# Will this change to a Trainium2 kernel pass its check?

The kernel runs 3 model parts in a row (vitl, musicgen, llama1b) on the 8 cores of one Trainium2 chip. It is written with Tile and Bass and kept as a source tree under src/, which a build step joins into one file. The check builds it, runs it in the instruction-level simulator with the race detector on, and compares the outputs with a reference. The source before the change passes.

## The change

~~~diff
--- a/src/common/consts.py
+++ b/src/common/consts.py
@@ -4,7 +4,7 @@
 NEG = -(2.0 ** 100)
 TABLE, _END = arena.stack(arena.CONSTS, [
     ("ident", [128, 128], BF), ("mask_qk", [128, 128], BF), ("mask_kq", [128, 128], BF), ("ones", [128, 64], BF),
-    ("picks", [128, NT, 64], BF), ("half2", [2, 2, 64], BF), ("sel8", [8, 4, 2, 64], BF), ("minus3", [3, 3, 128], BF),
+    ("picks", [128, NT, 64], BF), ("half2", [2, 2, 64], BF), ("sel8", [8, 8, 48], BF), ("minus3", [3, 3, 128], BF),
     ("minus8", [8, 8, 128], BF), ("pick16", [128, 32], BF), ("odd", [128, 2, 32], BF), ("neghalf", [128, 1], FP), ("zeros", [128, 512], BF)])
 assert _END <= arena.STATE
 def diagonal(nc, t, pattern, value):
@@ -22,7 +22,7 @@
     diagonal(nc, c["minus3"][:], [[-1, 3], [0, 128]], -1.0)
     diagonal(nc, c["half2"][:], [[-1, 2], [0, 64]], 1.0)
     diagonal(nc, c["minus8"][:], [[-1, 8], [0, 128]], -1.0)
-    diagonal(nc, c["sel8"][:], [[-1, 4], [-4, 2], [0, 64]], 1.0)
+    diagonal(nc, c["sel8"][:], [[-1, 8], [0, 48]], 1.0)
     for q, name in ((1, "mask_qk"), (-1, "mask_kq")):
         t = g.affine_select(c[name][:], c[name][:], [[-q, 128]], ALU.is_ge, NEG, base=0, channel_multiplier=q)
     t.then_inc(s.gp, 1)
--- a/src/common/norm_rows.py
+++ b/src/common/norm_rows.py
@@ -1,6 +1,6 @@
 from src.common import warm
-from src.common.shapes import ALU, HALF, OWN
-PIECE_TILES = ((0, 1, 4, 5), (2, 3, 6, 7))
+from src.common.shapes import ALU, OWN, half
+PIECE_TILES = ((0, 1, 2, 3), (4, 5, 6, 7))
 def run(k, n, src, ready, eps, gain, shift, mine, vectors=()):
     nc, sb, s = k.nc, k.sb, k.s
     st, mv, hg, scale = (sb[c] for c in ("stats", "mv", "hg", "scale"))
@@ -18,7 +18,8 @@
     v.wait_ge(s.dve, n.dve + 3)
     v.tensor_copy(mv[up, 0:1], mv[low, 0:1]).then_inc(s.dve, 1)
     v.wait_ge(s.dve, n.dve + 4)
-    v.scalar_tensor_tensor(hg[:], src, mv[:, 0:1], gain, ALU.subtract, ALU.mult).then_inc(s.dve, 1)
+    by_tile = lambda t: t.rearrange("r (c k) -> r c k", k=8)
+    v.scalar_tensor_tensor(hg[:].rearrange("r (k c) -> r c k", k=8), by_tile(src), mv[:, 0:1], by_tile(gain), ALU.subtract, ALU.mult).then_inc(s.dve, 1)
     v.wait_ge(s.gp, n.gp + 2)
     v.tensor_copy(mv[up, 3:4], mv[low, 3:4]).then_inc(s.dve, 1)
     v.wait_ge(s.dve, n.dve + 6)
@@ -28,17 +29,17 @@
     nc.gpsimd.wait_ge(s.gp, n.gp + 1)
     nc.gpsimd.tensor_tensor(mv[low, 3:4], mv[low, 2:3], sb["neghalf"][low, :], ALU.pow).then_inc(s.gp, 1)
     for a in range(2):
-        nc.tensor.matmul(k.ps[:, 1 + a, 0:256], lhsT=shift, rhs=sb["sel8"][:, 2 * a : 2 * a + 2, :, :].rearrange("q k n l -> q (k n l)"), start=True, stop=False)
+        nc.tensor.matmul(k.ps[:, 1 + a, 0:192], lhsT=shift, rhs=sb["sel8"][:, 4 * a : 4 * a + 4, :].rearrange("q k l -> q (k l)"), start=True, stop=False)
     warm.idle(k, 6)
     nc.tensor.wait_ge(s.dve, n.dve + 7)
-    for a in range(2):
-        for b in range(2):
-            at = 128 * (2 * a + b)
-            t = nc.tensor.matmul(k.ps[:, 1 + a, 128 * b : 128 * b + 128], lhsT=hg[:, at : at + 128], rhs=scale[:], start=False, stop=b == 1)
-        t.then_inc(s.pe, 1)
+    for kk in range(8):
+        for h in range(2):
+            t = nc.tensor.matmul(k.ps[half(h), 1 + kk // 4, OWN * (kk % 4) : OWN * (kk % 4) + OWN], lhsT=hg[:, 64 * kk : 64 * kk + 64],
+                                 rhs=scale[:, 64 * h : 64 * h + OWN], start=False, stop=kk % 4 == 3)
+        if kk % 4 == 3:
+            t.then_inc(s.pe, 1)
     def out(a):
-        return (mine[:, 4 * a : 4 * a + 4, :].rearrange("p (n b) l -> p b n l", n=2),
-                k.ps[:, 1 + a, 0:256].rearrange("p (b n l) -> p b n l", b=2, n=2)[:, :, :, :OWN])
+        return mine[:, 4 * a : 4 * a + 4, :].rearrange("p k l -> p (k l)"), k.ps[:, 1 + a, 0:192]
     nc.scalar.wait_ge(s.pe, n.pe + 1)
     nc.scalar.copy(*out(0)).then_inc(s.act, 1)
     v.wait_ge(s.pe, n.pe + 2)
--- a/src/common/stream.py
+++ b/src/common/stream.py
@@ -15,10 +15,17 @@
             k.nc.sync.wait_ge(k.s.load[n % RING], 16 * (n // RING))
         k.nc.sync.dma_start(out=dst, in_=src).then_inc(k.s.load[n % RING], 16)
 def vectors(k, engine, batch, pairs):
+    with k.nc.allow_non_contiguous_dma("a few hundred strided elements"):
+        start(k, engine, batch, pairs)
+def start(k, engine, batch, pairs):
     for dst, src in pairs:
         engine.dma_start(out=dst, in_=src).then_inc(k.s.vec[batch], 16)
 def tiles(w):
     return w.rearrange("(k p) m -> p k m", p=128)
+def runs(w):
+    if w.shape[0] == 1024:
+        return w.rearrange("(p k) m -> p k m", k=8)
+    return w.rearrange("(s p k) m -> p s k m", p=128, k=8)
 def parts(first, dst, src, count):
     step = dst.shape[1] // count
     return [Load(first + a, dst[:, step * a : step * a + step, :], src[:, step * a : step * a + step, :]) for a in range(count)]
--- a/src/llama1b/norm.py
+++ b/src/llama1b/norm.py
@@ -1,10 +1,10 @@
 from src.common import exchange, warm
 from src.common.sems import L_AG
-from src.common.shapes import ALU
+from src.common.shapes import ALU, half
 from src.llama1b import config as cfg
 def gain(k, n):
     nc, sb, s = k.nc, k.sb, k.s
-    nc.tensor.wait_ge(s.vec[cfg.VEC], 16)
+    nc.tensor.wait_ge(s.vec[cfg.VEC], 32)
     turned = k.ps[:, 2, :].bitcast(sb["gv"][:].dtype)[:, 0:16]
     nc.tensor.transpose(turned, sb["gv"][:], sb["ident"][:16, :16]).then_inc(s.pe, 1)
     nc.vector.wait_ge(s.pe, n.pe + 1)
@@ -16,6 +16,7 @@
     up, low = slice(64, 128), slice(0, 64)
     v = nc.vector
     v.wait_ge(s.act, n.act)
+    nc.scalar.wait_ge(s.act, n.act)
     v.bn_stats(st[:, 0:6], y1[:]).then_inc(s.dve, 1)
     v.wait_ge(s.dve, n.dve + 1)
     v.tensor_copy(st[low, 6:12], st[up, 0:6]).then_inc(s.dve, 1)
@@ -31,14 +32,17 @@
     v.tensor_copy(mv[up, 3:4], mv[low, 3:4]).then_inc(s.dve, 1)
     v.wait_ge(s.dve, n.dve + 6)
     v.tensor_scalar(sb["scale"][:, 0:32].rearrange("p (h t) -> p h t", h=2), sb["odd"][:, :, :16], mv[:, 3:4], None, ALU.mult).then_inc(s.dve, 1)
+    nc.scalar.copy(sb["y1p"][:].rearrange("r (k c) -> r c k", k=8), y1[:].rearrange("r (c k) -> r c k", k=8)).then_inc(s.act, 1)
     warm.idle(k, 6)
+    nc.tensor.wait_ge(s.act, n.act + 1)
     nc.tensor.wait_ge(s.dve, n.dve + 7)
-    for q in range(4):
-        t = nc.tensor.matmul(k.ps[:, 1, 32 * q : 32 * q + 32], lhsT=y1[:, 128 * q : 128 * q + 128], rhs=sb["scale"][:, 0:32], start=True, stop=True)
+    for kk in range(8):
+        for h in range(2):
+            t = nc.tensor.matmul(k.ps[half(h), 1, 16 * kk : 16 * kk + 16], lhsT=sb["y1p"][:, 64 * kk : 64 * kk + 64], rhs=sb["scale"][:, 16 * h : 16 * h + 16], start=True, stop=True)
     t.then_inc(s.pe, 1)
     nc.scalar.wait_ge(s.pe, n.pe + 1)
-    nc.scalar.copy(sb["lh"][:].rearrange("p (h q) t -> p q h t", h=2), k.ps[:, 1, 0:128].rearrange("p (q h t) -> p q h t", q=4, h=2)).then_inc(s.act, 1)
-    nc.gpsimd.wait_ge(s.act, n.act + 1)
+    nc.scalar.copy(sb["lh"][:].rearrange("p k t -> p (k t)"), k.ps[:, 1, 0:128]).then_inc(s.act, 1)
+    nc.gpsimd.wait_ge(s.act, n.act + 2)
     exchange.gather(k, sb["lhall"][:].rearrange("p r k t -> p r (k t)"), sb["lh"][:].rearrange("p k t -> p (k t)"), s.lh, L_AG, "R p f -> S p R f")
-    return n._replace(pe=n.pe + 1, act=n.act + 1, dve=n.dve + 7, gp=n.gp + 1)
+    return n._replace(pe=n.pe + 1, act=n.act + 2, dve=n.dve + 7, gp=n.gp + 1)
 
--- a/src/llama1b/plan.py
+++ b/src/llama1b/plan.py
@@ -1,20 +1,24 @@
 from src.common import arena, plan
 from src.common.arena import BF, FP, KB
 from src.common.shapes import CORES, HALF, KT
-from src.common.stream import parts, tiles
+from src.common.stream import parts, runs, tiles
 from src.llama1b import config as cfg
 WEIGHTS = {
     "l_wgate": ([128, 16, 1024], BF, 0), "l_wup": ([128, 16, 1024], BF, 32 * KB), "l_wdn": ([128, 8, 2048], BF, 64 * KB)}
 FRONT, FRONT_END = arena.stack(plan.LAYERS, [
-    ("lh", [128, KT, 16], BF), ("lhall", [128, CORES, KT, 16], BF), ("lh0", [128, CORES, KT, 16], BF), ("lh1", [128, CORES, KT, 16], BF),
+    ("lh", [128, KT, 16], BF), ("y1p", [128, HALF], BF), ("lhall", [128, CORES, KT, 16], BF), ("lh0", [128, CORES, KT, 16], BF), ("lh1", [128, CORES, KT, 16], BF),
     ("sl", [128, 8, 128], BF), ("hidT", [128, 8, 128], BF), ("fin", [128, HALF], BF)])
 BACK, BACK_END = arena.stack(plan.TABLE["q2"][2], [("lpart", [128, 2048], BF), *((f"y2_{c}", [128, HALF], BF) for c in range(cfg.CHUNKS))])
 assert BACK_END <= plan.TABLE["rec"][2]
 GAIN, END = arena.stack(plan.LAYERS + 21 * KB, [("gv", [16, 128], BF), ("gcol", [128, 16], FP)])
 TABLE = WEIGHTS | FRONT | BACK | GAIN
 def loads(k):
-    rows = ((cfg.GATE, "l_wgate", "gate"), (cfg.UP, "l_wup", "up"), (cfg.DOWN, "l_wdn", "down"))
-    return [x for at, name, c in rows for x in parts(at, k.sb[name][:], tiles(k.io["llama1b_w_" + c]), 8)]
+    sb, io, out = k.sb, k.io, []
+    for at, name, c in ((cfg.GATE, "l_wgate", "gate"), (cfg.UP, "l_wup", "up")):
+        for h in range(2):
+            out += parts(at + 4 * h, sb[name][:, 8 * h : 8 * h + 8, :], runs(io["llama1b_w_" + c])[:, h], 4)
+    return out + parts(cfg.DOWN, sb["l_wdn"][:], tiles(io["llama1b_w_down"]), 8)
 def vectors(k):
-    return [(k.sb["gv"][:], k.io["llama1b_g_m"].rearrange("(k p) -> k p", p=128))]
+    gain = k.io["llama1b_g_m"].rearrange("(s p k) -> s k p", s=2, k=8)
+    return [(k.sb["gv"][8 * h : 8 * h + 8, :], gain[h]) for h in range(2)]
 
--- a/src/musicgen/plan.py
+++ b/src/musicgen/plan.py
@@ -2,7 +2,7 @@
 from src.common.arena import BF, KB
 from src.common.plan import LAYERS
 from src.common.shapes import CORES, D, HALF, KT, NT, OWN
-from src.common.stream import Load, parts, tiles
+from src.common.stream import Load, parts, runs, tiles
 from src.musicgen import config as cfg
 WEIGHTS = {
     "m_wck": ([128, cfg.MK, 128], BF, 38 * KB), "m_wcv": ([128, cfg.MK, 128], BF, 38 * KB + 1536),
@@ -22,14 +22,14 @@
             Load(cfg.MEM, sb["mem"][:], io["musicgen_mem"])]
 def loads(k):
     sb, io = k.sb, k.io
-    some = lambda at, c, count: parts(at, sb["m_w" + c][:], tiles(io["musicgen_w_" + {"dn": "down"}.get(c, c)]), count)
-    out = [Load(cfg.WQ + j, sb["m_w" + c][:], tiles(io["musicgen_w_" + c])) for j, c in enumerate("qkv")]
+    some = lambda at, c, count: parts(at, sb["m_w" + c][:], (runs if c in ("cq", "up") else tiles)(io["musicgen_w_" + {"dn": "down"}.get(c, c)]), count)
+    out = [Load(cfg.WQ + j, sb["m_w" + c][:], runs(io["musicgen_w_" + c])) for j, c in enumerate("qkv")]
     return out + some(cfg.WO, "o", 4) + some(cfg.WCQ, "cq", 4) + some(cfg.WCO, "co", 4) + some(cfg.WUP, "up", 2) + some(cfg.WDN, "dn", 2)
 def vectors(k):
     io, sb, out = k.io, k.sb, []
     for i, c in enumerate("acm"):
         gain = io["musicgen_g_" + c].rearrange("(n f) -> n f", n=2)
         out += [(sb[f"gain{i + 1}"][64 * h : 64 * h + 64, :], gain[h : h + 1, :].broadcast_to([64, HALF])) for h in range(2)]
-        out.append((sb[f"shift{i + 1}"][:], io["musicgen_b_" + c].rearrange("(k p) -> k p", p=128)))
+        out.append((sb[f"shift{i + 1}"][:], io["musicgen_b_" + c].rearrange("(p k) -> k p", k=8)))
     return out
 
--- a/src/musicgen/source.py
+++ b/src/musicgen/source.py
@@ -22,8 +22,7 @@
     nc.gpsimd.wait_ge(s.pe, n.pe)
     nc.gpsimd.memset(sb["cmix"][:, 384:], 0.0)
     nc.gpsimd.memset(sb["cq"][:], 0.0).then_inc(s.gp, 1)
-    nc.gpsimd.wait_ge(s.dve, n.dve + 1)
-    nc.gpsimd.wait_ge(s.ag[1], 16)
-    exchange.gather(k, sb["kv"][:], sb["kvmine"][:], s.kv, MISC, "R p a m -> S p R a m")
     return n._replace(pe=n.pe + 2, act=n.act + 1, dve=n.dve + 1, gp=n.gp + 1)
+def send(k):
+    exchange.gather(k, k.sb["kv"][:], k.sb["kvmine"][:], k.s.kv, MISC, "R p a m -> S p R a m")
 
--- a/src/schedule.py
+++ b/src/schedule.py
@@ -49,23 +49,24 @@
         n = m_norm.run(k, n)
         mlp.emptied(k, 0)
         nc.gpsimd.wait_ge(s.ag[3], 16)
+        m_source.send(k)
         outputs.send(k, "y0", "y0all", s.rows[0])
         for which, count in ((V_MIX, 16), (V_AG, 32), (V_RS, 48)):
             nc.gpsimd.wait_ge(s.sent[which], count)
         nc.gpsimd.memset(k.sb["y1all"][:], 0.0).then_inc(s.gp, 1)
         n = n._replace(gp=n.gp + 1)
-        stream.issue(k, w[27:33], after=[(s.sent[M_AG], 32)])
+        stream.issue(k, w[27:32], after=[(s.sent[M_AG], 32)])
         n = m_attention.run(k, n)
         warm.idle(k, 5)
         outputs.await_rows(k, s.rows[0], s.stored[0])
-        stream.issue(k, w[33:42], after=[(s.sent[M_MIX], 16)])
+        stream.issue(k, w[32:41], after=[(s.sent[M_MIX], 16)])
         n = m_project.run(k, n)
         n = m_cross.queries(k, n)
         n = m_cross.run(k, n)
         n = m_project_cross.run(k, n)
-        stream.issue(k, w[42:46], after=[(s.sent[M_AG2], 32)])
+        stream.issue(k, w[41:45], after=[(s.sent[M_AG2], 32)])
         n = m_mlp.run(k, n)
-        stream.issue(k, w[46:49], after=[(s.sent[M_RS], 48)])
+        stream.issue(k, w[45:47], after=[(s.sent[M_RS], 48)])
         stream.vectors(k, nc.sync, l_cfg.VEC, l_plan.vectors(k))
         n = m_out.run(k, n)
         close(k, n)
@@ -79,7 +80,7 @@
         n = l_norm.gain(k, n)
         nc.gpsimd.wait_ge(s.lh, 16)
         outputs.send(k, "y1", "y1all", s.rows[1])
-        stream.issue(k, w[49:60], after=[(s.sent[L_AG], 16)])
+        stream.issue(k, w[47:60], after=[(s.sent[L_AG], 16)])
         outputs.await_rows(k, s.rows[1], s.stored[1])
         warm.idle(k, 6)
         n = l_gate_up.run(k, n)
--- a/src/vitl/plan.py
+++ b/src/vitl/plan.py
@@ -2,7 +2,7 @@
 from src.common.arena import BF, FP, KB
 from src.common.plan import LAYERS
 from src.common.shapes import D, HALF, KT, NT, T
-from src.common.stream import Load, parts, tiles
+from src.common.stream import Load, parts, runs, tiles
 from src.vitl import config as cfg
 WEIGHTS = {
     "v_wq": ([128, KT, 128], BF, 0), "v_wk": ([128, KT, 128], BF, 2 * KB), "v_wv": ([128, KT, 128], BF, 4 * KB),
@@ -20,7 +20,7 @@
     out = [Load(cfg.X + i, sb["x"][:, i, :], io["vitl_x"][128 * i : 128 * i + 128, :]) for i in range(NT)]
     out += [Load(cfg.WQ + j, sb["v_w" + c][:], tiles(io["vitl_w_" + c])) for j, c in enumerate("qkv")]
     out += parts(cfg.WO, sb["v_wo"][:], tiles(io["vitl_w_o"]), 4)
-    return out + parts(cfg.WUP, sb["v_wup"][:], tiles(io["vitl_w_up"]), 2) + parts(cfg.WDN, sb["v_wdn"][:], tiles(io["vitl_w_down"]), 2)
+    return out + parts(cfg.WUP, sb["v_wup"][:], runs(io["vitl_w_up"]), 2) + parts(cfg.WDN, sb["v_wdn"][:], tiles(io["vitl_w_down"]), 2)
 def vectors_in(k):
     vp, io = k.sb["vp"], k.io
     row = lambda v: v.rearrange("(k p) -> k p", p=128)
@@ -30,6 +30,6 @@
     io, sb = k.io, k.sb
     gain = io["vitl_g_m"].rearrange("(n f) -> n f", n=2)
     out = [(sb["gain0"][64 * n : 64 * n + 64, :], gain[n : n + 1, :].broadcast_to([64, HALF])) for n in range(2)]
-    out.append((sb["shift0"][:], io["vitl_b_m"].rearrange("(k p) -> k p", p=128)))
+    out.append((sb["shift0"][:], io["vitl_b_m"].rearrange("(p k) -> k p", k=8)))
     return out + [(sb["v_" + c][:], io["vitl_b_" + d].rearrange("(n f) -> n f", n=2)) for c, d in (("bo", "o"), ("bdn", "down"))]
 
~~~

## Review

The diff moves the kv gather into a new function send of src/musicgen/source.py, called from src/schedule.py, shifts the stream slices in src/schedule.py and permutes the feature order of several weights. This look reads src/schedule.py, which holds two hunks of the diff: what stands ahead of each issue and gather, on which engine, and which waits guard them?

~~~text
$ cat -n src/schedule.py | sed -n '22,100p'
22	        stream.issue(k, w[0:8])
23	        n = consts.build(k, n)
24	        stream.issue(k, w[8:16])
25	        stream.vectors(k, nc.sync, v_cfg.VEC_MID, v_plan.vectors_mid(k))
26	        nc.tensor.wait_ge(s.dve, 1)
27	        warm.idle(k, 24)
28	        n = v_norm.run(k, n)
29	        stream.vectors(k, nc.gpsimd, v_cfg.VEC_OWN, own_rows(k))
30	        nc.gpsimd.wait_ge(s.vec[v_cfg.VEC_OWN], 96)
31	        nc.gpsimd.wait_ge(s.pe, n.pe)
32	        exchange.tell(k, s.entered, release=[k.sb["x"][:], k.sb["xn"][:]])
33	        stream.issue(k, w[16:17], after=[(s.pe, n.pe)])
34	        n = v_attention.run(k, n)
35	        warm.idle(k, 4)
36	        stream.issue(k, w[17:21], after=[(s.sent[V_MIX], 16)])
37	        n = v_project.run(k, n)
38	        n = m_source.run(k, n)
39	        stream.issue(k, w[21:24], after=[(s.sent[V_AG], 32)])
40	        stream.vectors(k, nc.sync, m_cfg.VEC, m_plan.vectors(k))
41	        n = v_mlp.run(k, n)
42	        stream.issue(k, w[24:27], after=[(s.sent[V_RS], 48)])
43	        n = v_out.run(k, n)
44	        close(k, n)
45	    return n
46	def musicgen(k, n, w):
47	    nc, s = k.nc, k.s
48	    with section(k, "musicgen", s.done[1], [(s.stored[0], "y0all")]):
49	        n = m_norm.run(k, n)
50	        mlp.emptied(k, 0)
51	        nc.gpsimd.wait_ge(s.ag[3], 16)
52	        outputs.send(k, "y0", "y0all", s.rows[0])
53	        for which, count in ((V_MIX, 16), (V_AG, 32), (V_RS, 48)):
54	            nc.gpsimd.wait_ge(s.sent[which], count)
55	        nc.gpsimd.memset(k.sb["y1all"][:], 0.0).then_inc(s.gp, 1)
56	        n = n._replace(gp=n.gp + 1)
57	        stream.issue(k, w[27:33], after=[(s.sent[M_AG], 32)])
58	        n = m_attention.run(k, n)
59	        warm.idle(k, 5)
60	        outputs.await_rows(k, s.rows[0], s.stored[0])
61	        stream.issue(k, w[33:42], after=[(s.sent[M_MIX], 16)])
62	        n = m_project.run(k, n)
63	        n = m_cross.queries(k, n)
64	        n = m_cross.run(k, n)
65	        n = m_project_cross.run(k, n)
66	        stream.issue(k, w[42:46], after=[(s.sent[M_AG2], 32)])
67	        n = m_mlp.run(k, n)
68	        stream.issue(k, w[46:49], after=[(s.sent[M_RS], 48)])
69	        stream.vectors(k, nc.sync, l_cfg.VEC, l_plan.vectors(k))
70	        n = m_out.run(k, n)
71	        close(k, n)
72	    return n
73	def llama1b(k, n, w):
74	    nc, s = k.nc, k.s
75	    chunks = range(l_cfg.CHUNKS)
76	    with section(k, "llama1b", s.done[2], [(s.stored[1], "y1all")] + [(s.stored[2 + c], f"y2_{c}") for c in chunks]):
77	        n = l_norm.run(k, n)
78	        mlp.emptied(k, m_cfg.REDUCE)
79	        n = l_norm.gain(k, n)
80	        nc.gpsimd.wait_ge(s.lh, 16)
81	        outputs.send(k, "y1", "y1all", s.rows[1])
82	        stream.issue(k, w[49:60], after=[(s.sent[L_AG], 16)])
83	        outputs.await_rows(k, s.rows[1], s.stored[1])
84	        warm.idle(k, 6)
85	        n = l_gate_up.run(k, n)
86	        n = l_down.run(k, n)
87	        for c in chunks:
88	            nc.gpsimd.wait_ge(s.fin[c], 16)
89	            nc.gpsimd.nop().then_inc(s.stored[2 + c], 1)
90	        for which, count in ((MISC, 80), (M_AG, 32), (M_MIX, 16), (M_AG2, 32), (M_RS, 48), (L_AG, 16), (L_RS, 64), (L_FIN, 64), (ROWS, 2 * outputs.SENT)):
91	            nc.gpsimd.wait_ge(s.sent[which], count)
92	        close(k, n)
93	    return n
94	def run(k, n, outs):
95	    store = lambda out, name: k.nc.sync.dma_start(out=out.rearrange("(i p) c -> p i c", p=128), in_=k.sb[name][:])
96	    w = loads(k)
97	    n = vitl(k, n, w)
98	    n = musicgen(k, n, w)
99	    store(outs[0], "y0all")
100	    n = llama1b(k, n, w)
~~~

The schedule showed the moved gather would follow m_norm.run and a wait on ag[3], and that weight loads 32, 41, 45, 47 and 48 change their gate. The diff's hunk in src/musicgen/plan.py leads here: where do kv, kvmine and the weights lie, and how many loads are listed?

~~~text
$ cat -n src/musicgen/plan.py | sed -n '1,36p'
1	from src.common import arena
2	from src.common.arena import BF, KB
3	from src.common.plan import LAYERS
4	from src.common.shapes import CORES, D, HALF, KT, NT, OWN
5	from src.common.stream import Load, parts, tiles
6	from src.musicgen import config as cfg
7	WEIGHTS = {
8	    "m_wck": ([128, cfg.MK, 128], BF, 38 * KB), "m_wcv": ([128, cfg.MK, 128], BF, 38 * KB + 1536),
9	    "m_wq": ([128, KT, 128], BF, 41 * KB), "m_wk": ([128, KT, 128], BF, 43 * KB), "m_wv": ([128, KT, 128], BF, 45 * KB),
10	    "m_wo": ([128, KT, D], BF, 47 * KB), "m_wcq": ([128, KT, D], BF, 63 * KB), "m_wco": ([128, KT, D], BF, 79 * KB),
11	    "m_wup": ([128, KT, 512], BF, 96 * KB), "m_wdn": ([128, 4, D], BF, 104 * KB),
12	}
13	OTHERS, END = arena.stack(LAYERS, [
14	    ("mem", [128, 128 * cfg.MK], BF), ("memT", [128, cfg.MK, 128], BF), ("kvmine", [128, 2, 128], BF),
15	    ("kv", [128, CORES, 2, 128], BF), ("cq", [128, CORES, 2, 64], BF), ("cp", [128, CORES, 2, OWN], BF),
16	    ("ctop", [128, CORES], BF), ("ctopT", [CORES, 2, 64], BF), ("crec", [128, CORES, OWN], arena.FP),
17	    ("cmix", [128, CORES * OWN + 16], BF), ("y1all", [128, NT, D], BF)])
18	TABLE = WEIGHTS | OTHERS
19	def loads_source(k):
20	    sb, io = k.sb, k.io
21	    return [Load(cfg.WCK, sb["m_wck"][:], tiles(io["musicgen_w_ck"])), Load(cfg.WCV, sb["m_wcv"][:], tiles(io["musicgen_w_cv"])),
22	            Load(cfg.MEM, sb["mem"][:], io["musicgen_mem"])]
23	def loads(k):
24	    sb, io = k.sb, k.io
25	    some = lambda at, c, count: parts(at, sb["m_w" + c][:], tiles(io["musicgen_w_" + {"dn": "down"}.get(c, c)]), count)
26	    out = [Load(cfg.WQ + j, sb["m_w" + c][:], tiles(io["musicgen_w_" + c])) for j, c in enumerate("qkv")]
27	    return out + some(cfg.WO, "o", 4) + some(cfg.WCQ, "cq", 4) + some(cfg.WCO, "co", 4) + some(cfg.WUP, "up", 2) + some(cfg.WDN, "dn", 2)
28	def vectors(k):
29	    io, sb, out = k.io, k.sb, []
30	    for i, c in enumerate("acm"):
31	        gain = io["musicgen_g_" + c].rearrange("(n f) -> n f", n=2)
32	        out += [(sb[f"gain{i + 1}"][64 * h : 64 * h + 64, :], gain[h : h + 1, :].broadcast_to([64, HALF])) for h in range(2)]
33	        out.append((sb[f"shift{i + 1}"][:], io["musicgen_b_" + c].rearrange("(k p) -> k p", p=128)))
34	    return out
~~~

Those lines placed kvmine and kv early in a stack from LAYERS and listed nineteen loads after the three source loads. Open hazards: consumers still assuming the old tile order, MISC counts for the moved gather, moved constants, moved lhall bytes beside kvmine, and load gates. Which lines of src/ use PIECE_TILES, sel8, MISC, kvmine, s.kv, norm_rows or half?

~~~text
$ grep -rnE 'PIECE_TILES|sel8|\bMISC\b|kvmine|s\.kv\b|norm_rows|def half|\bRING\b|half\(h\)|def loads|\bLAYERS\b|ag\[3\]' src
src/vitl/project.py:1:from src.common import norm_rows, rows
src/vitl/project.py:13:    n = norm_rows.run(k, n, src, (s.pe, n.pe), cfg.EPS, sb["gain0"][:], sb["shift0"][:], sb["mine0"])
src/vitl/project.py:16:    return norm_rows.keep(k, n, src)
src/vitl/plan.py:3:from src.common.plan import LAYERS
src/vitl/plan.py:11:X_AT, XN_AT, HT_AT = LAYERS, LAYERS + 6 * KB, LAYERS + 12 * KB
src/vitl/plan.py:12:OTHERS, END = arena.stack(LAYERS + 18 * KB, [
src/vitl/plan.py:18:def loads(k):
src/musicgen/cross.py:1:from src.common.norm_rows import PIECE_TILES
src/musicgen/cross.py:2:from src.common.sems import RING
src/musicgen/cross.py:5:ORDER = PIECE_TILES[0] + PIECE_TILES[1]
src/musicgen/cross.py:11:        nc.tensor.wait_ge(s.load[load % RING], 16 * (load // RING + 1))
src/musicgen/cross.py:27:    nc.tensor.wait_ge(s.kv, 16)
src/musicgen/norm_in.py:1:from src.common import norm_rows
src/musicgen/norm_in.py:7:    n = norm_rows.run(k, n, sb["y0"][:], (s.act, n.act), cfg.EPS, sb["gain1"][:], sb["shift1"][:], sb["mine1"],
src/musicgen/source.py:2:from src.common.sems import MISC, RING
src/musicgen/source.py:8:        nc.tensor.wait_ge(s.load[load % RING], 16 * (load // RING + 1))
src/musicgen/source.py:21:    nc.vector.tensor_copy(sb["kvmine"][:], k.ps[:, 4, 0:256].rearrange("p (a m) -> p a m", a=2)).then_inc(s.dve, 1)
src/musicgen/source.py:27:    exchange.gather(k, sb["kv"][:], sb["kvmine"][:], s.kv, MISC, "R p a m -> S p R a m")
src/musicgen/project.py:1:from src.common import norm_rows, rows
src/musicgen/project.py:9:    n = norm_rows.run(k, n, src, (s.pe, n.pe), cfg.EPS, sb["gain2"][:], sb["shift2"][:], sb["mine0"])
src/musicgen/project.py:11:    return norm_rows.keep(k, n, src)
src/musicgen/plan.py:3:from src.common.plan import LAYERS
src/musicgen/plan.py:13:OTHERS, END = arena.stack(LAYERS, [
src/musicgen/plan.py:14:    ("mem", [128, 128 * cfg.MK], BF), ("memT", [128, cfg.MK, 128], BF), ("kvmine", [128, 2, 128], BF),
src/musicgen/plan.py:19:def loads_source(k):
src/musicgen/plan.py:23:def loads(k):
src/musicgen/attention.py:3:from src.common.norm_rows import PIECE_TILES
src/musicgen/attention.py:9:    n = qkv.run(k, n, ("m_wq", "m_wk", "m_wv"), cfg.WQ, lambda kk: tile(k, cfg.GATHER_IN, kk), PIECE_TILES[0] + PIECE_TILES[1], arrivals(k, cfg.GATHER_IN), (4, 5, 6))
src/musicgen/project_cross.py:1:from src.common import norm_rows, rows
src/musicgen/project_cross.py:11:    n = norm_rows.run(k, n, src, (s.pe, n.pe), cfg.EPS, sb["gain3"][:], sb["shift3"][:], sb["mine1"])
src/musicgen/project_cross.py:14:    return norm_rows.keep(k, n, src)
src/schedule.py:4:from src.common.sems import L_AG, L_FIN, L_RS, M_AG, M_AG2, M_MIX, M_RS, MISC, ROWS, V_AG, V_MIX, V_RS
src/schedule.py:15:def loads(k):
src/schedule.py:51:        nc.gpsimd.wait_ge(s.ag[3], 16)
src/schedule.py:90:        for which, count in ((MISC, 80), (M_AG, 32), (M_MIX, 16), (M_AG2, 32), (M_RS, 48), (L_AG, 16), (L_RS, 64), (L_FIN, 64), (ROWS, 2 * outputs.SENT)):
src/common/norm_rows.py:3:PIECE_TILES = ((0, 1, 4, 5), (2, 3, 6, 7))
src/common/norm_rows.py:31:        nc.tensor.matmul(k.ps[:, 1 + a, 0:256], lhsT=shift, rhs=sb["sel8"][:, 2 * a : 2 * a + 2, :, :].rearrange("q k n l -> q (k n l)"), start=True, stop=False)
src/common/stream.py:2:from src.common.sems import RING
src/common/stream.py:14:        if n >= RING:
src/common/stream.py:15:            k.nc.sync.wait_ge(k.s.load[n % RING], 16 * (n // RING))
(72 lines in all)
~~~

The output was cut at 40 of 72 lines. It showed PIECE_TILES used in src/musicgen/cross.py and src/musicgen/attention.py, a wait on s.kv in src/musicgen/cross.py line 27, and RING waits in src/common/stream.py. This look follows PIECE_TILES into src/musicgen/cross.py: does its code pair tiles with the old order, and which engine waits for kv?

~~~text
$ cat -n src/musicgen/cross.py | sed -n '1,60p'
1	from src.common.norm_rows import PIECE_TILES
2	from src.common.sems import RING
3	from src.common.shapes import ACT, ALU, AX, CORES, KT, OWN, narrow
4	from src.musicgen import config as cfg
5	ORDER = PIECE_TILES[0] + PIECE_TILES[1]
6	def queries(k, n):
7	    nc, sb, s = k.nc, k.sb, k.s
8	    nc.tensor.wait_ge(s.act, n.act - 1)
9	    nc.tensor.wait_ge(s.dve, n.dve - 1)
10	    for load in range(cfg.WCQ, cfg.WCQ + 4):
11	        nc.tensor.wait_ge(s.load[load % RING], 16 * (load // RING + 1))
12	    for r in range(CORES):
13	        for a, kk in enumerate(ORDER):
14	            t = nc.tensor.matmul(k.ps[:, 3 + r // 4, 48 * (r % 4) : 48 * (r % 4) + 48], lhsT=sb["m_wcq"][:, kk, 128 * r : 128 * r + 128],
15	                                 rhs=sb["mine0"][:, a, :], start=a == 0, stop=a == KT - 1)
16	        if r % 4 == 3:
17	            t.then_inc(s.pe, 1)
18	    for b, (engine, copy, sem) in enumerate(((nc.scalar, nc.scalar.copy, s.act), (nc.vector, nc.vector.tensor_copy, s.dve))):
19	        engine.wait_ge(s.pe, n.pe + b + 1)
20	        for h in range(2):
21	            H = slice(64 * h, 64 * h + 64)
22	            copy(sb["cq"][H, 4 * b : 4 * b + 4, h, :OWN], k.ps[H, 3 + b, 0:192].rearrange("p (r l) -> p r l", r=4)).then_inc(sem, 1)
23	    return n._replace(pe=n.pe + 2, act=n.act + 2, dve=n.dve + 2)
24	def run(k, n):
25	    nc, sb, s = k.nc, k.sb, k.s
26	    cq, kv, cp = sb["cq"], sb["kv"], sb["cp"]
27	    nc.tensor.wait_ge(s.kv, 16)
28	    nc.tensor.wait_ge(s.act, n.act)
29	    nc.tensor.wait_ge(s.dve, n.dve)
30	    for r in range(CORES):
31	        t = nc.tensor.matmul(k.ps[:, 5 + r // 4, 128 * (r % 4) : 128 * (r % 4) + 128], lhsT=cq[:, r, :, :].rearrange("p h l -> p (h l)"),
32	                             rhs=kv[:, r, 0, :], start=True, stop=True)
33	        if r % 4 == 3:
34	            t.then_inc(s.pe, 1)
35	    keyed = lambda r: k.ps[:, 1 + r // 4, 96 * (r % 4) : 96 * (r % 4) + 96].rearrange("p (h l) -> p h l", h=2)
36	    for r in range(CORES):
37	        nc.tensor.matmul(keyed(r), lhsT=kv[:, r, 0, :], rhs=cq[:, r, :, :OWN], start=r % 4 == 0, stop=False, skip_group_check=True)
38	    for b in range(2):
39	        nc.vector.wait_ge(s.pe, n.pe + b + 1)
40	        nc.vector.reduce_max(sb["ctop"][:, 4 * b : 4 * b + 4], k.ps[:, 5 + b, :].rearrange("p (r m) -> p r m", r=4), axis=AX.X).then_inc(s.dve, 1)
41	    nc.tensor.wait_ge(s.dve, n.dve + 2)
42	    nc.tensor.transpose(narrow(k, 7)[0:8, 0:128], sb["ctop"][:], sb["ident"][:]).then_inc(s.pe, 1)
43	    nc.vector.wait_ge(s.pe, n.pe + 3)
44	    nc.vector.tensor_copy(sb["ctopT"][:].rearrange("r h l -> r (h l)"), narrow(k, 7)[0:8, 0:128]).then_inc(s.dve, 1)
45	    nc.tensor.wait_ge(s.dve, n.dve + 3)
46	    for r in range(CORES):
47	        t = nc.tensor.matmul(keyed(r), lhsT=sb["minus8"][:, r, :], rhs=sb["ctopT"][:, :, :OWN], start=False, stop=r % 4 == 3, skip_group_check=True)
48	        if r % 4 == 3:
49	            t.then_inc(s.pe, 1)
50	    for b in range(2):
51	        nc.scalar.wait_ge(s.pe, n.pe + 4 + b)
52	        nc.scalar.activation(cp[:, 4 * b : 4 * b + 4, :, :].rearrange("p r h l -> p (r h l)"), k.ps[:, 1 + b, 0:384], ACT.Exp, scale=0.125).then_inc(s.act, 1)
53	    for b in range(2):
54	        nc.tensor.wait_ge(s.act, n.act + b + 1)
55	        for h in range(2):
56	            H = slice(64 * h, 64 * h + 64)
57	            for r in range(4 * b, 4 * b + 4):
58	                nc.tensor.matmul(k.ps[H, 3, 48 * r : 48 * r + 48], lhsT=kv[:, r, 1, H], rhs=cp[:, r, h, :], start=True, stop=True)
59	            t = nc.tensor.matmul(k.ps[H, 4, 192 * b : 192 * b + 192].rearrange("p (r l) -> p r l", r=4), lhsT=sb["ones"][:], rhs=cp[:, 4 * b : 4 * b + 4, h, :], start=True, stop=True)
60	    t.then_inc(s.pe, 1)
~~~

Both sides in src/musicgen/cross.py use ORDER, so mine0 position and m_wcq tile follow one tuple; the PE wait on s.kv stands at line 27. The diff's schedule hunk calls mlp.emptied just before the moved gather. This look opens src/common/mlp.py: which tile order do the gathered pieces carry, which semaphores mark them, and does it match the new PIECE_TILES?

~~~text
$ cat -n src/common/mlp.py | sed -n '1,66p'
1	from src.common import exchange, warm
2	from src.common.norm_rows import PIECE_TILES
3	from src.common.sems import AG_SLOTS, RING, RS_SLOTS
4	from src.common.shapes import D, HALF, NT, T, by_token, natural
5	DOWN = (7, 1, 2, 3, 4, 5)
6	def up(k, n, w, first, parts, piece, leave):
7	    nc, sb, s = k.nc, k.sb, k.s
8	    warm.idle(k, 8)
9	    nc.tensor.wait_ge(s.dve, n.dve)
10	    for a in range(2):
11	        slot = (piece + a) % AG_SLOTS
12	        nc.tensor.wait_ge(s.ag[slot], 16 * ((piece + a) // AG_SLOTS + 1))
13	        if a == 0:
14	            for load in range(first, first + parts):
15	                nc.tensor.wait_ge(s.load[load % RING], 16 * (load // RING + 1))
16	        for m in range(4):
17	            for q, kk in enumerate(PIECE_TILES[a]):
18	                t = nc.tensor.matmul(natural(k.ps[:, 3 + m, :T]), lhsT=sb[w][:, kk, 128 * m : 128 * m + 128],
19	                                     rhs=by_token(sb[f"ag{slot}"][:, :, q, :]), start=a + q == 0, stop=a * q == 3)
20	            if a:
21	                t.then_inc(s.pe, 1)
22	    for m in range(4):
23	        leave(m)
24	    return n._replace(pe=n.pe + 4)
25	def down(k, n, w, first, parts, piece, which, hidden, piece_in, tell):
26	    nc, sb, s = k.nc, k.sb, k.s
27	    for load in range(first, first + parts):
28	        nc.tensor.wait_ge(s.load[load % RING], 16 * (load // RING + 1))
29	    if tell:
30	        nc.gpsimd.wait_ge(s.pe, n.pe)
31	        exchange.tell(k, s.ag_free, release=[sb[f"ag{piece_in % AG_SLOTS}"][:], sb[f"ag{(piece_in + 1) % AG_SLOTS}"][:]])
32	    def product(i, h, m):
33	        return nc.tensor.matmul(k.ps[:, DOWN[2 * i + h], :], lhsT=sb["hid"][:, m, 128 * i : 128 * i + 128], rhs=sb[w][:, m, HALF * h : HALF * h + HALF], start=m == 0, stop=m == 3)
34	    for h in range(2):
35	        for m in range(3):
36	            if h == 0:
37	                nc.tensor.wait_ge(*hidden(m))
38	            product(0, h, m)
39	    nc.tensor.wait_ge(*hidden(3))
40	    for i in range(NT):
41	        for h in range(2):
42	            for m in range(3 if i == 0 else 0, 4):
43	                t = product(i, h, m)
44	            t.then_inc(s.pe, 1)
45	            bank = k.ps[:, DOWN[2 * i + h], :]
46	            engine, copy, sem = (nc.vector, nc.vector.tensor_copy, s.dve) if h == 0 else (nc.scalar, nc.scalar.copy, s.act)
47	            engine.wait_ge(s.pe, n.pe + 2 * i + h + 1)
48	            copy(sb["part"][:, i, HALF * h : HALF * h + HALF], bank).then_inc(sem, 1)
49	        nc.gpsimd.wait_ge(s.dve, n.dve + i + 1)
50	        nc.gpsimd.wait_ge(s.act, n.act + i + 1)
51	        slot = (piece + i) % RS_SLOTS
52	        if piece + i >= RS_SLOTS:
53	            nc.gpsimd.wait_ge(s.rs_free, 16 * ((piece + i) // RS_SLOTS))
54	        exchange.scatter(k, sb[f"rs{slot}"][:], sb["part"][:, i, :], s.rs[slot], which, "R (S j) c -> S (R j) c")
55	    nc.tensor.wait_ge(s.dve, n.dve + 1)
56	    warm.idle(k, 6)
57	    return n._replace(pe=n.pe + 6, act=n.act + 3, dve=n.dve + 3)
58	def collect(k, n, piece):
59	    nc, sb, s = k.nc, k.sb, k.s
60	    slots = [(piece + i) % RS_SLOTS for i in range(NT)]
61	    for i, slot in enumerate(slots):
62	        nc.tensor.wait_ge(s.rs[slot], 16 * ((piece + i) // RS_SLOTS + 1))
63	        for h in range(2):
64	            t = nc.tensor.matmul(k.ps[64 * h : 64 * h + 64, 0, :], lhsT=sb["picks"][:, i, :], rhs=sb[f"rs{slot}"][:, HALF * h : HALF * h + HALF], start=False, stop=i == NT - 1)
65	    t.then_inc(s.pe, 1)
66	    return n._replace(pe=n.pe + 1)
~~~

In src/common/mlp.py lines 17 to 19 tile kk and position q both come from PIECE_TILES, so up follows the new order; collect at line 64 already accumulates into 64-partition halves. The earlier name search was cut, leaving MISC open. Which lines of src/ name MISC, sent, kv, the stack's kvmine neighbours or the ag waits that would order the moved gather?

~~~text
$ grep -rnE 'MISC|s\.sent\[|kvmine|"kv"|ag\[|lhall|sel8|vec\[|"hT"|HT_AT|vectors_mid|FRONT_END|GAIN\b|wait_ge\(s\.gp' src
src/vitl/norm_in.py:18:    g.wait_ge(s.gp, n.gp + 1)
src/vitl/norm_in.py:28:        g.wait_ge(s.gp, n.gp + 2 * i + 3)
src/vitl/norm_in.py:33:        v.wait_ge(s.gp, n.gp + at)
src/vitl/norm_in.py:35:    nc.tensor.wait_ge(s.gp, n.gp - 1)
src/vitl/norm_in.py:36:    nc.tensor.wait_ge(s.vec[cfg.VEC_IN], 16 * 6)
src/vitl/norm_in.py:48:            a.activation(sb["hT"][:, kk, :], src, ACT.Identity, bias=bias, scale=gain).then_inc(s.act, 1)
src/vitl/norm_in.py:50:            v.tensor_scalar(sb["hT"][:, kk, :], src, gain, bias, ALU.mult, ALU.add).then_inc(s.dve, 1)
src/vitl/project.py:7:    nc.tensor.wait_ge(s.vec[cfg.VEC_OWN], 16 * 6)
src/vitl/project.py:8:    nc.tensor.wait_ge(s.vec[cfg.VEC_MID], 16 * 5)
src/vitl/plan.py:11:X_AT, XN_AT, HT_AT = LAYERS, LAYERS + 6 * KB, LAYERS + 12 * KB
src/vitl/plan.py:17:    "x": ([128, NT, D], BF, X_AT), "xn": ([128, NT, D], BF, XN_AT), "hT": ([128, KT, T], BF, HT_AT)}
src/vitl/plan.py:29:def vectors_mid(k):
src/vitl/attention.py:9:    n = qkv.run(k, n, ("v_wq", "v_wk", "v_wv"), cfg.WQ, lambda kk: sb["hT"][:, kk, :], range(KT), when, (4, 5, 6), bias=sb["vcol"][:, 16:19])
src/musicgen/cross.py:26:    cq, kv, cp = sb["cq"], sb["kv"], sb["cp"]
src/musicgen/norm_in.py:8:                      vectors=(s.vec[cfg.VEC], 16 * 9))
src/musicgen/source.py:2:from src.common.sems import MISC, RING
src/musicgen/source.py:21:    nc.vector.tensor_copy(sb["kvmine"][:], k.ps[:, 4, 0:256].rearrange("p (a m) -> p a m", a=2)).then_inc(s.dve, 1)
src/musicgen/source.py:26:    nc.gpsimd.wait_ge(s.ag[1], 16)
src/musicgen/source.py:27:    exchange.gather(k, sb["kv"][:], sb["kvmine"][:], s.kv, MISC, "R p a m -> S p R a m")
src/musicgen/plan.py:14:    ("mem", [128, 128 * cfg.MK], BF), ("memT", [128, cfg.MK, 128], BF), ("kvmine", [128, 2, 128], BF),
src/musicgen/plan.py:15:    ("kv", [128, CORES, 2, 128], BF), ("cq", [128, CORES, 2, 64], BF), ("cp", [128, CORES, 2, OWN], BF),
src/schedule.py:4:from src.common.sems import L_AG, L_FIN, L_RS, M_AG, M_AG2, M_MIX, M_RS, MISC, ROWS, V_AG, V_MIX, V_RS
src/schedule.py:25:        stream.vectors(k, nc.sync, v_cfg.VEC_MID, v_plan.vectors_mid(k))
src/schedule.py:30:        nc.gpsimd.wait_ge(s.vec[v_cfg.VEC_OWN], 96)
src/schedule.py:36:        stream.issue(k, w[17:21], after=[(s.sent[V_MIX], 16)])
src/schedule.py:39:        stream.issue(k, w[21:24], after=[(s.sent[V_AG], 32)])
src/schedule.py:42:        stream.issue(k, w[24:27], after=[(s.sent[V_RS], 48)])
src/schedule.py:51:        nc.gpsimd.wait_ge(s.ag[3], 16)
src/schedule.py:54:            nc.gpsimd.wait_ge(s.sent[which], count)
src/schedule.py:57:        stream.issue(k, w[27:33], after=[(s.sent[M_AG], 32)])
src/schedule.py:61:        stream.issue(k, w[33:42], after=[(s.sent[M_MIX], 16)])
src/schedule.py:66:        stream.issue(k, w[42:46], after=[(s.sent[M_AG2], 32)])
src/schedule.py:68:        stream.issue(k, w[46:49], after=[(s.sent[M_RS], 48)])
src/schedule.py:82:        stream.issue(k, w[49:60], after=[(s.sent[L_AG], 16)])
src/schedule.py:90:        for which, count in ((MISC, 80), (M_AG, 32), (M_MIX, 16), (M_AG2, 32), (M_RS, 48), (L_AG, 16), (L_RS, 64), (L_FIN, 64), (ROWS, 2 * outputs.SENT)):
src/schedule.py:91:            nc.gpsimd.wait_ge(s.sent[which], count)
src/common/section.py:17:    nc.gpsimd.wait_ge(s.gp, n.gp)
src/common/outputs.py:17:                             local_sem=k.s.sent[ROWS], pid=to.pnc, routing_id=to.rid, dma_engine_mask=ENGINES)
src/common/norm_rows.py:22:    v.wait_ge(s.gp, n.gp + 2)
src/common/norm_rows.py:28:    nc.gpsimd.wait_ge(s.gp, n.gp + 1)
(64 lines in all)
~~~

The 40 lines shown of 64 had sent[MISC] awaited at src/schedule.py line 90, by gpsimd at count 80; 24 matches stayed unseen. The DVE wait that ordered kvmine's copy before the gather would vanish, and src/common/section.py line 17 came up with a gpsimd wait. What waits does that file place at a section's start and close?

~~~text
$ cat -n src/common/section.py | sed -n '1,60p'
1	from contextlib import contextmanager
2	@contextmanager
3	def section(k, name, done, stored=()):
4	    nc = k.nc
5	    listed = {(sem, 1): [k.sb[t][:]] for sem, t in stored}
6	    k.sb.used.clear()
7	    with k.tc.tile_critical(name=name, done=listed):
8	        yield
9	        for engine in (nc.tensor, nc.vector, nc.scalar, nc.gpsimd):
10	            engine.nop().then_inc(done, 1)
11	        listed[(done, 4)] = [k.sb[t][:] for t in sorted(k.sb.used - {t for _, t in stored})] + [k.ps[:]]
12	def close(k, n):
13	    s, nc = k.s, k.nc
14	    nc.tensor.wait_ge(s.pe, n.pe)
15	    nc.scalar.wait_ge(s.act, n.act)
16	    nc.vector.wait_ge(s.dve, n.dve)
17	    nc.gpsimd.wait_ge(s.gp, n.gp)
~~~

src/common/section.py closes PE, ACT, DVE and gpsimd each on its own count and lists used tiles for later sections; it shows no gpsimd wait on DVE, but src/common/mlp.py line 49 gives one between source and send. The diff rewrites src/common/norm_rows.py: how are scale, hg and HALF used in lines the hunks leave out, and does any of them keep the old layout?

~~~text
$ cat -n src/common/norm_rows.py | sed -n '1,64p'
1	from src.common import warm
2	from src.common.shapes import ALU, HALF, OWN
3	PIECE_TILES = ((0, 1, 4, 5), (2, 3, 6, 7))
4	def run(k, n, src, ready, eps, gain, shift, mine, vectors=()):
5	    nc, sb, s = k.nc, k.sb, k.s
6	    st, mv, hg, scale = (sb[c] for c in ("stats", "mv", "hg", "scale"))
7	    up, low = slice(64, 128), slice(0, 64)
8	    v = nc.vector
9	    v.wait_ge(*ready)
10	    if vectors:
11	        v.wait_ge(*vectors)
12	        nc.tensor.wait_ge(*vectors)
13	    v.bn_stats(st[:, 0:6], src).then_inc(s.dve, 1)
14	    v.wait_ge(s.dve, n.dve + 1)
15	    v.tensor_copy(st[low, 6:12], st[up, 0:6]).then_inc(s.dve, 1)
16	    v.wait_ge(s.dve, n.dve + 2)
17	    v.bn_aggr(mv[low, 0:2], st[low, :]).then_inc(s.dve, 1)
18	    v.wait_ge(s.dve, n.dve + 3)
19	    v.tensor_copy(mv[up, 0:1], mv[low, 0:1]).then_inc(s.dve, 1)
20	    v.wait_ge(s.dve, n.dve + 4)
21	    v.scalar_tensor_tensor(hg[:], src, mv[:, 0:1], gain, ALU.subtract, ALU.mult).then_inc(s.dve, 1)
22	    v.wait_ge(s.gp, n.gp + 2)
23	    v.tensor_copy(mv[up, 3:4], mv[low, 3:4]).then_inc(s.dve, 1)
24	    v.wait_ge(s.dve, n.dve + 6)
25	    v.tensor_scalar(scale[:], sb["ident"][:], mv[:, 3:4], None, ALU.mult).then_inc(s.dve, 1)
26	    nc.gpsimd.wait_ge(s.dve, n.dve + 3)
27	    nc.gpsimd.tensor_scalar(mv[low, 2:3], mv[low, 1:2], eps, None, ALU.add).then_inc(s.gp, 1)
28	    nc.gpsimd.wait_ge(s.gp, n.gp + 1)
29	    nc.gpsimd.tensor_tensor(mv[low, 3:4], mv[low, 2:3], sb["neghalf"][low, :], ALU.pow).then_inc(s.gp, 1)
30	    for a in range(2):
31	        nc.tensor.matmul(k.ps[:, 1 + a, 0:256], lhsT=shift, rhs=sb["sel8"][:, 2 * a : 2 * a + 2, :, :].rearrange("q k n l -> q (k n l)"), start=True, stop=False)
32	    warm.idle(k, 6)
33	    nc.tensor.wait_ge(s.dve, n.dve + 7)
34	    for a in range(2):
35	        for b in range(2):
36	            at = 128 * (2 * a + b)
37	            t = nc.tensor.matmul(k.ps[:, 1 + a, 128 * b : 128 * b + 128], lhsT=hg[:, at : at + 128], rhs=scale[:], start=False, stop=b == 1)
38	        t.then_inc(s.pe, 1)
39	    def out(a):
40	        return (mine[:, 4 * a : 4 * a + 4, :].rearrange("p (n b) l -> p b n l", n=2),
41	                k.ps[:, 1 + a, 0:256].rearrange("p (b n l) -> p b n l", b=2, n=2)[:, :, :, :OWN])
42	    nc.scalar.wait_ge(s.pe, n.pe + 1)
43	    nc.scalar.copy(*out(0)).then_inc(s.act, 1)
44	    v.wait_ge(s.pe, n.pe + 2)
45	    v.tensor_copy(*out(1)).then_inc(s.dve, 1)
46	    return n._replace(pe=n.pe + 2, act=n.act + 1, dve=n.dve + 8, gp=n.gp + 2)
47	def keep(k, n, src):
48	    nc, sb, s = k.nc, k.sb, k.s
49	    nc.scalar.copy(sb["hi"][:], src).then_inc(s.act, 1)
50	    nc.vector.wait_ge(s.act, n.act + 1)
51	    nc.vector.tensor_tensor(sb["lo"][:], src, sb["hi"][:], ALU.subtract).then_inc(s.dve, 1)
52	    return n._replace(act=n.act + 1, dve=n.dve + 1)
~~~

src/common/norm_rows.py imports HALF without naming it in its body, keeps scale as a row-diagonal product of ident, and copies both output banks at fixed counts; no old layout remains there. The llama1b hunks reorder gate and up weights and lh. This look reads src/llama1b/gate_up.py, called in src/schedule.py line 85: which lh tile and weight tile does it pair, and on which load waits?

~~~text
$ cat -n src/llama1b/gate_up.py | sed -n '1,50p'
1	from src.common.sems import RING
2	from src.common.shapes import ACT, ALU, CORES, KT
3	from src.llama1b import config as cfg
4	def run(k, n):
5	    nc, sb, s = k.nc, k.sb, k.s
6	    for half, (engine, sem) in enumerate(((nc.vector, s.dve), (nc.gpsimd, s.gp))):
7	        engine.wait_ge(s.lh, 16)
8	        g = sb["gcol"][:, 8 * half : 8 * half + 8].unsqueeze(1).unsqueeze(3).broadcast_to([128, CORES, KT, 16])
9	        engine.wait_ge(s.dve, n.dve)
10	        engine.tensor_tensor(sb[f"lh{half}"][:], sb["lhall"][:], g, ALU.mult).then_inc(sem, 1)
11	    slots = lambda t: t.rearrange("p r (i j) -> p i r j", i=2)
12	    acc = lambda up, m: k.ps[:, 3 + 2 * up + m % 2, 128 * (m // 2) : 128 * (m // 2) + 128]
13	    for up, (w, first) in enumerate((("l_wgate", cfg.GATE), ("l_wup", cfg.UP))):
14	        for m in range(8):
15	            if m >= 2:
16	                nc.tensor.wait_ge(*((s.dve, n.dve + m) if up else (s.act, n.act + m - 1)))
17	            for kk in range(16):
18	                if m == 0 and kk % 2 == 0:
19	                    load = first + kk // 2
20	                    nc.tensor.wait_ge(s.load[load % RING], 16 * (load // RING + 1))
21	                if m == 0 and not up and kk % 8 == 0:
22	                    nc.tensor.wait_ge(*((s.gp, n.gp + 1) if kk else (s.dve, n.dve + 1)))
23	                t = nc.tensor.matmul(acc(up, m).rearrange("p (i r j) -> p i r j", i=2, r=8), lhsT=sb[w][:, kk, 128 * m : 128 * m + 128],
24	                                     rhs=slots(sb[f"lh{kk // 8}"][:, :, kk % 8, :]), start=kk == 0, stop=kk == 15)
25	            t.then_inc(s.pe, 1)
26	    for m in range(8):
27	        nc.scalar.wait_ge(s.pe, n.pe + m + 1)
28	        nc.scalar.activation(sb["sl"][:, m, :], acc(0, m), ACT.Silu).then_inc(s.act, 1)
29	        nc.vector.wait_ge(s.pe, n.pe + 8 + m + 1)
30	        nc.vector.wait_ge(s.act, n.act + m + 1)
31	        nc.vector.tensor_tensor(sb["hidT"][:, m, :], acc(1, m), sb["sl"][:, m, :], ALU.mult).then_inc(s.dve, 1)
32	    return n._replace(pe=n.pe + 16, act=n.act + 8, dve=n.dve + 9, gp=n.gp + 1)
~~~

src/llama1b/gate_up.py pairs weight tile kk with lh half kk // 8, tile kk % 8 and gcol of that half, matching the reordered loads. Earlier lines passed PIECE_TILES to qkv with tile and arrivals from src/musicgen/attention.py. Which lines define tile, arrivals and half, derive slots from PIECE_TILES, start bank 0 for collect, or name the DMA semaphores?

~~~text
$ grep -rnE 'def tile|def arrivals|ag\{|index\(|def half|half = |import .*half|local_sem|remote_sem|PIECE_TILES|ps\[:, 0, |in PIECE|lambda kk|for .*order|when\(|sum\(|l_plan\.loads|m_plan\.loads|def issue|_END <=|END <=' src
src/main.py:15:def tile_stack_vitl_musicgen_llama1b_kernel(tc, ins, outs):
src/vitl/norm_in.py:6:    return sum(e == engine for e in LEAVE[: k + 1])
src/vitl/attention.py:9:    n = qkv.run(k, n, ("v_wq", "v_wk", "v_wv"), cfg.WQ, lambda kk: sb["hT"][:, kk, :], range(KT), when, (4, 5, 6), bias=sb["vcol"][:, 16:19])
src/musicgen/cross.py:1:from src.common.norm_rows import PIECE_TILES
src/musicgen/cross.py:5:ORDER = PIECE_TILES[0] + PIECE_TILES[1]
src/musicgen/attention.py:3:from src.common.norm_rows import PIECE_TILES
src/musicgen/attention.py:9:    n = qkv.run(k, n, ("m_wq", "m_wk", "m_wv"), cfg.WQ, lambda kk: tile(k, cfg.GATHER_IN, kk), PIECE_TILES[0] + PIECE_TILES[1], arrivals(k, cfg.GATHER_IN), (4, 5, 6))
src/schedule.py:16:    return stream.check(v_plan.loads(k) + m_plan.loads_source(k) + m_plan.loads(k) + l_plan.loads(k))
src/common/outputs.py:16:                g.remote_dma(sb[full][J * r : J * r + J, i, HALF * h : HALF * h + HALF], sb[y][at : at + J, :], remote_sem=arrived,
src/common/outputs.py:17:                             local_sem=k.s.sent[ROWS], pid=to.pnc, routing_id=to.rid, dma_engine_mask=ENGINES)
src/common/norm_rows.py:3:PIECE_TILES = ((0, 1, 4, 5), (2, 3, 6, 7))
src/common/stream.py:10:def issue(k, loads, after=()):
src/common/stream.py:20:def tiles(w):
src/common/mlp.py:2:from src.common.norm_rows import PIECE_TILES
src/common/mlp.py:17:            for q, kk in enumerate(PIECE_TILES[a]):
src/common/mlp.py:19:                                     rhs=by_token(sb[f"ag{slot}"][:, :, q, :]), start=a + q == 0, stop=a * q == 3)
src/common/mlp.py:31:        exchange.tell(k, s.ag_free, release=[sb[f"ag{piece_in % AG_SLOTS}"][:], sb[f"ag{(piece_in + 1) % AG_SLOTS}"][:]])
src/common/rows.py:2:from src.common.shapes import HALF, KT, OWN, half
src/common/consts.py:9:assert _END <= arena.STATE
src/common/consts.py:43:            v.reduce_sum(c["picks"][:, i, J * i : J * i + J], c["ident"][:].rearrange("p (r j) -> p j r", j=J), axis=AX.X)
src/common/consts.py:44:        v.reduce_sum(c["pick16"][:, :16].rearrange("p (i j) -> p i j", j=8), c["ident"][:].rearrange("p (i r j) -> p i j r", i=2, j=8), axis=AX.X)
src/common/plan.py:14:    *((f"ag{i}", [128, CORES, 4, OWN], BF) for i in range(AG_SLOTS)),
src/common/exchange.py:3:    t = k.nc.gpsimd.remote_dma_broadcast_einops(dst, src, remote_sem=arrived, local_sem=k.s.sent[which], repeat=pattern, sizes=sizes or None)
src/common/exchange.py:4:    assert t.ins.remote_sem_inc() == t.ins.local_sem_inc() == 16
src/common/exchange.py:6:    t = k.nc.gpsimd.remote_dma_broadcast_einops(dst, src, remote_sem=arrived, local_sem=k.s.sent[which], rearrange=pattern, sizes=sizes or None)
src/common/exchange.py:7:    assert t.ins.remote_sem_inc() == t.ins.local_sem_inc() == 16
src/common/exchange.py:9:    t = k.nc.gpsimd.remote_sem_update_broadcast(sem, k.s.sent[MISC], release=list(release))
src/common/exchange.py:10:    assert t.ins.remote_sem_inc() == t.ins.local_sem_inc() == 16
src/common/sems.py:36:        ag=[far(f"ag{i}") for i in range(AG_SLOTS)], ag_free=far("ag_free"),
src/common/shapes.py:30:def half(h):
src/common/qkv.py:7:        for a, kk in enumerate(order):
src/common/gather.py:2:from src.common.norm_rows import PIECE_TILES
src/common/gather.py:13:        exchange.gather(k, sb[f"ag{slot}"][:], sb[mine][:, 4 * a : 4 * a + 4, :], s.ag[slot], which, "R p q l -> S p R q l")
src/common/gather.py:14:def tile(k, piece, kk):
src/common/gather.py:15:    a = 0 if kk in PIECE_TILES[0] else 1
src/common/gather.py:16:    return by_token(k.sb[f"ag{(piece + a) % AG_SLOTS}"][:, :, PIECE_TILES[a].index(kk), :])
src/common/gather.py:17:def arrivals(k, piece):
src/common/gather.py:18:    return {PIECE_TILES[a][0]: [(k.s.ag[(piece + a) % AG_SLOTS], 16 * ((piece + a) // AG_SLOTS + 1))] for a in range(2)}
src/build.py:112:            self.edit(n.lineno, line.index(n.name.encode(), line.index(b"class " if isinstance(n, ast.ClassDef) else b"def ", n.col_offset) + 4), n.name, self.prefix + n.name)
src/build.py:185:            if x not in begun and (x in m.strong or not any(needs(x, y, set()) for y in begun - set(order))):
(42 lines in all)
~~~

src/common/gather.py lines 14 to 18 derive slot, index and arrival from PIECE_TILES, so attention follows the new tuple; half is defined in src/common/shapes.py line 30, and the shown lines did not name the start for collect. The diff's 64-partition matmuls in src/common/norm_rows.py now accumulate onto a full-partition start: which lines of the library decide accumulation groups, and strided DMA permission?

~~~text
$ grep -rnE 'skip_group_check|group_check|pending_group|accumulation group|zero_region|def allow_non_contiguous_dma|not start' lib/concourse
(library or docs, not printed)
~~~

The library search pointed to line 729 of the primitives stub for the matmul group flag, and to line 1585 of bass.py, where the strided-DMA permission used by the hunk is defined. This look reads the stub around line 729: does it state how a group started on the full partition range may be continued and stopped per 64-partition half?

~~~text
$ cat -n lib/concourse/bass_primitives_rust.pyi | sed -n '712,785p'
(library or docs, not printed)
~~~

The stub listed the group flag and tile position of matmul but stated no rule for stopping a group per 64-partition half, so that point stays open. The consumers of mine that were read take their tile order from PIECE_TILES, and the counts and gates read fit the new order. Does the changed kernel pass?

## Verdict

1. The change makes a normalised tile hold features 8p+k, permutes weights, gains and biases to match, sends kv later and delays some loads.
2. Values: src/musicgen/cross.py 13-15, src/common/mlp.py 17-19 and src/common/gather.py 14-18 derive order from PIECE_TILES. src/llama1b/gate_up.py 8 and 23-24 pair gcol, lh and weight tile as the new loads do.
3. kvmine: the gather loses its DVE wait. src/common/mlp.py 49 makes gpsimd wait for a later DVE count before the send. ag[3], src/schedule.py 51, replaces ag[1]; PE still waits on s.kv, src/musicgen/cross.py 27. Line 90 of src/schedule.py waits for MISC 80, the same total.
4. Memory: lhall moves up by y1p and likely reaches kvmine but stops before kv. A peer sends lhall after its musicgen stages, which likely order it behind the kv reads through s.kv and the scatters.
5. Loads 32, 41, 45, 47 and 48 are issued later, none earlier in the shown slices. PE waits on m_wup, src/common/mlp.py 14-15, and on gate and up, src/llama1b/gate_up.py 18-20, come after their gates, so no cycle appears.
6. Open and weightiest: the bank group started on 128 partitions is stopped per half. src/common/mlp.py 64 stops halves alike, but its start was not read. It likely holds.

Forecast: passes.

## The check

~~~text
tile_stack_vitl_musicgen_llama1b.py: 40 modules, 1211 lines
Relative error of output 0 in the simulator: 3.888e-03
Relative error of output 1 in the simulator: 6.344e-03
Relative error of output 2 in the simulator: 7.656e-03
1 passed
~~~

## What the pass rests on

The check passed with relative errors of 3.888e-03, 6.344e-03 and 7.656e-03, so the half-bank group that was left open holds in this run. The change rests on one shared tile order between norm_rows, which now writes tiles 0 to 7 in sequence, and its consumers. Does restoring just the old tuple break the result?

PIECE_TILES tells src/common/mlp.py, src/common/gather.py and src/musicgen/cross.py which weight tile belongs to each position of mine. The changed norm_rows writes positions 0 to 7 as tiles 0 to 7 by its own loop. With the old tuple, positions 2 to 5 would be multiplied by weight tiles 4, 5, 2 and 3. Waits, counts and the placement of the tiles stay the same, so the kernel should run to its end and the comparison with the reference should fail.

~~~diff
--- a/src/common/norm_rows.py
+++ b/src/common/norm_rows.py
@@ -1,6 +1,6 @@
 from src.common import warm
 from src.common.shapes import ALU, OWN, half
-PIECE_TILES = ((0, 1, 2, 3), (4, 5, 6, 7))
+PIECE_TILES = ((0, 1, 4, 5), (2, 3, 6, 7))
 def run(k, n, src, ready, eps, gain, shift, mine, vectors=()):
     nc, sb, s = k.nc, k.sb, k.s
     st, mv, hg, scale = (sb[c] for c in ("stats", "mv", "hg", "scale"))
~~~

Wrong values are likely: the build and the race detector should stay quiet, all 8 cores should finish, and the relative error of output 0, and likely of outputs 1 and 2, should exceed the tolerance.

~~~text
tile_stack_vitl_musicgen_llama1b.py: 40 modules, 1211 lines
Relative error of output 0 in the simulator: 4.906e-01
Relative error of output 1 in the simulator: 8.864e-01
Relative error of output 2 in the simulator: 9.365e-01
E   AssertionError: relative error 4.906010e-01 > 2e-2 in output 0
E   assert 0.4906009785271539 < 0.02
1 failed
~~~

## Why

The changed src/common/norm_rows.py fills positions 0 to 7 of mine with tiles 0 to 7, and its PIECE_TILES names the same order. By that tuple src/common/mlp.py and src/musicgen/cross.py pair positions with weight tiles, and src/common/gather.py finds the position of a tile. The changed kernel passed with relative errors up to 7.656e-03; with just the old tuple restored, output 0 failed at 4.906e-01 against a limit of 2e-2. The runs do not isolate the later kv gather, the moved lhall, the changed load gates, the 64-partition matmuls or the features regrouped by the function runs. In these runs, as in the source before the change, the outputs matched the reference where PIECE_TILES named the order in which norm_rows filled mine, and output 0 failed where it named another.

Read before the verdict: src/schedule.py:22-100, src/musicgen/plan.py:1-36, src/musicgen/cross.py:1-60, src/common/mlp.py:1-66, src/common/section.py:1-60, src/common/norm_rows.py:1-64, src/llama1b/gate_up.py:1-50, lib/concourse/bass_primitives_rust.pyi:712-785.
